# Will this change to a Trainium2 kernel pass its check?

The kernel runs 3 model parts in a row (unet, mamba780, pythia1b) on the 8 cores of one Trainium2 chip. It is written with Tile and Bass and kept as a source tree under src/, which a build step joins into one file. The check builds it, runs it in the instruction-level simulator with the race detector on, and compares the outputs with a reference. The source before the change passes.

## The change

~~~diff
--- a/src/common/exchange.py
+++ b/src/common/exchange.py
@@ -14,11 +14,15 @@
     def straight(piece, a, b):
         to_all(k, buf[:, 0:8, a:b], wide[:, a:b], "R p t -> S p R t", arrival(k, n, piece), local)
     k.pool.wait_ge(sem, value - 1)
+    if n == 2:
+        probe(k, "g2")
     straight("A", 0, cut)
     k.pool.wait_ge(sem, value)
     for h in range(2):
         to_all(k, buf[:, 8 + h, 0:width], fold[h : 32 * js : 2, :], "R (j c) t -> S (R c) (j t)", arrival(k, n, "F"), local, j=js)
     straight("B", cut, width)
+    if n == 2:
+        probe_wait(k, "g2")
 def engines(rank):
     mask = get_cc_xor_peer_info(rank, rank).peer_dma_mask
     return [e for e in range(16) if mask >> e & 1]
@@ -47,6 +51,25 @@
         r = arm.logical % CORES
         if r:
             k.pool.wait_ge(k.sem("p2p"), calls * len(engines(r)))
+            k.pool.wait_ge(k.sem("mn.sqa"), 7)
+        else:
+            k.pool.nop()
+DBG = {"g2": [("in.x", 32), ("in.g", 16), ("in.v1", 32), ("in.v", 256), ("in.grp", 1), ("in.pe", 3), ("in.dv", 9)],
+       "p24": [("un.qa", 2), ("un.qd", 3), ("un.cv", 4), ("un.res", 2), ("un.sc", 6), ("un.mx", 12), ("un.st", 10)],
+       "po": [("mc.ac", 5), ("mc.pe", 5), ("mc.dv", 6), ("md.ac", 7), ("md.dv", 9), ("md.pe", 1), ("mf.pe", 5)]}
+def probe(k, name):
+    for arm in k.pool.switch_core_id(n=128):
+        r = arm.logical % CORES
+        if r == 0:
+            k.pool.nop()
+            continue
+        peer = get_cc_xor_peer_info(arm.logical, r)
+        k.pool.remote_sem_update(k.sem(DBG[name][r - 1][0]), k.sem("mn.sqa"), peer.peer_pid, peer.peer_routing_id, 1 << engines(r)[0])
+def probe_wait(k, name):
+    for arm in k.pool.switch_core_id(n=128):
+        if arm.logical % CORES == 0:
+            for r in range(1, CORES):
+                k.pool.wait_ge(k.sem(DBG[name][r - 1][0]), DBG[name][r - 1][1] + 1)
         else:
             k.pool.nop()
 
--- a/src/mamba/output.py
+++ b/src/mamba/output.py
@@ -1,4 +1,4 @@
-from src.common.exchange import to_all
+from src.common.exchange import probe, probe_wait, to_all
 from src.common.kernel import ALU, AXIS, BF
 from src.common.roots import by_act
 from src.common.stream import RING, TURN, ring
@@ -39,8 +39,10 @@
     p.wait_ge(k.sem("mg.sq"), 1)
     to_all(k, s["ssg24"][:].unsqueeze(2), s["ssq"][128 - LAST : 128, 2:3], "R p i -> S p R i", here, sent)
     p.wait_ge(k.sem("mo.p24"), 1)
+    probe(k, "p24")
     for n in range(3):
         to_all(k, s["r24"][:, :, 512 * n : 512 * n + 512], s["p24"][32 * n : 32 * n + LAST, :], "R (h a) c -> S (R a) h c", here, sent, h=2)
+    probe_wait(k, "p24")
 def sum24(k, bank):
     s, pe, v, dv = k.sb, k.pe, k.dve, k.sem("mo.dv24")
     bank_s = bank[:, 12 * LAST : 13 * LAST]
--- a/src/pythia/output.py
+++ b/src/pythia/output.py
@@ -1,4 +1,4 @@
-from src.common.exchange import deal, to_all
+from src.common.exchange import deal, probe, probe_wait, to_all
 from src.common.kernel import ALU, AXIS
 from src.common.stream import RING, TURN, ring
 from src.common.turn import columns, turn
@@ -31,7 +31,9 @@
     v.wait_ge(k.sem("po.pe"), 1)
     v.tensor_copy(s["po"][:].rearrange("p c t -> p (c t)"), bank[:, 0 : TOK * CHUNKS]).then_inc(dv, 1)
     p.wait_ge(dv, 3)
+    probe(k, "po")
     deal(k, s["rv"][:], s["po"][:].rearrange("p c t -> p (c t)"), "R p (S f) -> S p R f", k.sem("po.r"), k.sem("mg.l"))
+    probe_wait(k, "po")
 def reduce_dve(k):
     s, v, dv = k.sb, k.dve, k.sem("po.dv")
     v.wait_ge(k.sem("po.r"), 16)
~~~

## Review

The diff adds probe and probe_wait to src/common/exchange.py and reuses semaphores such as in.x, un.qa and mn.sqa. How do to_all, deal and the final wait in this file use semaphores and the Pool queue?

~~~text
$ cat -n src/common/exchange.py | sed -n '1,60p'
1	from concourse.replica_groups import get_cc_xor_peer_info
2	from src.common.kernel import CORES
3	PIECES = 64
4	def to_all(k, dst, src, pattern, arrived, local, **sizes):
5	    return k.pool.remote_dma_broadcast_einops(dst, src, remote_sem=arrived, local_sem=local, repeat=pattern, sizes=sizes or None)
6	def deal(k, dst, src, pattern, arrived, local):
7	    return k.pool.remote_dma_broadcast_einops(dst, src, remote_sem=arrived, local_sem=local, rearrange=pattern)
8	def arrival(k, n, piece):
9	    return k.sem(f"ag{n % 2}{piece}")
10	def gather160(k, n, buf, wide, fold, cut, sem, value):
11	    width = wide.shape[1]
12	    js = width // 128
13	    local = k.sem(f"agl{n}")
14	    def straight(piece, a, b):
15	        to_all(k, buf[:, 0:8, a:b], wide[:, a:b], "R p t -> S p R t", arrival(k, n, piece), local)
16	    k.pool.wait_ge(sem, value - 1)
17	    straight("A", 0, cut)
18	    k.pool.wait_ge(sem, value)
19	    for h in range(2):
20	        to_all(k, buf[:, 8 + h, 0:width], fold[h : 32 * js : 2, :], "R (j c) t -> S (R c) (j t)", arrival(k, n, "F"), local, j=js)
21	    straight("B", cut, width)
22	def engines(rank):
23	    mask = get_cc_xor_peer_info(rank, rank).peer_dma_mask
24	    return [e for e in range(16) if mask >> e & 1]
25	GAIN = sum(len(engines(r)) for r in range(1, CORES))
26	def to_rank0(k, moves, sem):
27	    for arm in k.pool.switch_core_id(n=128):
28	        r = arm.logical % CORES
29	        if r == 0:
30	            k.pool.nop()
31	            continue
32	        peer = get_cc_xor_peer_info(arm.logical, r)
33	        assert peer.peer_dma_mask == sum(1 << e for e in engines(r))
34	        todo = moves(r)
35	        for i, (dst, src) in enumerate(todo):
36	            mask = sum(1 << e for e in engines(r)[i :: len(todo)])
37	            k.pool.remote_dma(dst, src, k.sem(sem), k.sem("p2p"), peer.peer_pid, peer.peer_routing_id, mask)
38	def on_rank0_wait(k, sem, value, ready):
39	    for arm in k.pool.switch_core_id(n=128):
40	        if arm.logical % CORES == 0:
41	            k.pool.wait_ge(k.sem(sem), value)
42	        else:
43	            k.pool.nop()
44	    k.pool.nop().then_inc(k.sem(ready), 1)
45	def sends_done(k, calls):
46	    for arm in k.pool.switch_core_id(n=128):
47	        r = arm.logical % CORES
48	        if r:
49	            k.pool.wait_ge(k.sem("p2p"), calls * len(engines(r)))
50	        else:
51	            k.pool.nop()
~~~

The lines show that sends_done waits on p2p and to_rank0 sends with p2p as local semaphore; the added probe sends with mn.sqa as local semaphore. From the diff's names: which lines increment or wait on mn.sqa and on the un.*, mc.*, md.* and mf.* semaphores in DBG?

~~~text
$ grep -rnE 'mn\.sq|un\.(qa|qd|cv|res|sc|mx|st)"|m[cdf]\.(ac|pe|dv)"' src
src/mamba/norm.py:6:SPLIT = (("mn.sqd", range(0, 6)), ("mn.sqa", range(6, 10)))
src/mamba/norm.py:13:        k.dve.tensor_tensor(sq[:, ch], y[:, ch], y[:, ch], ALU.mult).then_inc(k.sem("mn.sqd"), 1)
src/mamba/norm.py:15:        k.act.activation(sq[:, ch], y[:, ch], ACT.Square).then_inc(k.sem("mn.sqa"), 1)
src/mamba/decay.py:5:    s, v, a, dv, ac = k.sb, k.dve, k.act, k.sem("md.dv"), k.sem("md.ac")
src/mamba/decay.py:29:    s, pe, v, a, dv, ac = k.sb, k.pe, k.dve, k.act, k.sem("md.dv"), k.sem("md.ac")
src/mamba/decay.py:32:    pe.matmul(bank[:, 18:36], s["ones_f"][:], s["da"][:]).then_inc(k.sem("md.pe"), 1)
src/mamba/decay.py:33:    v.wait_ge(k.sem("md.pe"), 1)
src/mamba/decay.py:43:    s, pe, a, fp, fa = k.sb, k.pe, k.act, k.sem("mf.pe"), k.sem("mf.ac")
src/mamba/decay.py:46:        pe.wait_ge(k.sem("md.dv"), 9)
src/mamba/conv.py:8:    k.dve.memset(k.sb["uS"][:, :, 0:LEFT], 0.0).then_inc(k.sem("mc.dv"), 1)
src/mamba/conv.py:13:    v.tensor_tensor(k.sb["uS"][:, x, LEFT : LEFT + 384], k.ps[1 + x][:, 0:384], k.sb["Rb"][:], ALU.mult).then_inc(k.sem("mc.dv"), 1)
src/mamba/conv.py:16:    pe.wait_ge(k.sem("mc.dv"), 2 + PLACE[x])
src/mamba/conv.py:20:    mm.then_inc(k.sem("mc.pe"), 1)
src/mamba/conv.py:24:    a.wait_ge(k.sem("mc.pe"), 1 + x)
src/mamba/conv.py:25:    a.activation(out, k.ps[1 + x][:, 0:384], ACT.Silu).then_inc(k.sem("mc.ac"), 1)
src/mamba/ssd.py:9:    pe.wait_ge(k.sem("mc.ac"), 2)
src/mamba/ssd.py:18:        v.wait_ge(k.sem("mf.ac"), 6 * c + 6)
src/mamba/ssd.py:24:    pe.wait_ge(k.sem("mc.ac"), 5)
src/mamba/ssd.py:42:    v.wait_ge(k.sem("md.ac"), 7)
src/schedule.py:103:    k.pe.wait_ge(k.sem("mf.ac"), 16)
src/schedule.py:107:    k.pe.wait_ge(k.sem("mf.ac"), 18)
src/unet/conv.py:9:    pe, cv = k.pe, k.sem("un.cv")
src/unet/conv.py:60:    vec, v, cv = k.sb["vec"], k.dve, k.sem("un.cv")
src/unet/conv.py:72:    s, vec, v, cv, dv = k.sb, k.sb["vec"], k.dve, k.sem("un.cv"), k.sem("un.res")
src/unet/attention.py:12:        pe.wait_ge(k.sem("un.qa"), 1)
src/unet/attention.py:13:        pe.wait_ge(k.sem("un.qd"), 1)
src/unet/attention.py:15:        pe.wait_ge(k.sem("un.qa"), 2)
src/unet/attention.py:16:        pe.wait_ge(k.sem("un.qd"), 2)
src/unet/attention.py:18:        pe.wait_ge(k.sem("un.mx"), 2 * t - 2)
src/unet/attention.py:22:    pe.matmul(hi[:], q[64:128, at : at + 128], key[64:128, :]).then_inc(k.sem("un.sc"), 1)
src/unet/attention.py:25:    v.wait_ge(k.sem("un.sc"), t + 1)
src/unet/attention.py:28:        v.tensor_reduce(k.sb["negm"][:, head, col : col + 1], k.ps[bank][:], AXIS.X, ALU.max, negate=True).then_inc(k.sem("un.mx"), 1)
src/unet/attention.py:35:    k.pe.wait_ge(k.sem("un.mx"), value)
src/unet/attention.py:38:    mm.then_inc(k.sem("un.st"), 1)
src/unet/attention.py:47:        pe.wait_ge(k.sem("un.qa"), 2)
src/unet/attention.py:48:        pe.wait_ge(k.sem("un.qd"), 2)
src/unet/attention.py:50:        pe.wait_ge(k.sem("un.qd"), 3)
src/unet/attention.py:56:    mm.then_inc(k.sem("un.st"), 1)
src/unet/attention.py:58:        a.wait_ge(k.sem("un.st"), 5)
src/unet/attention.py:60:    a.wait_ge(k.sem("un.st"), 2 + rt if rt < 3 else 6)
(49 lines in all)
~~~

The grep showed mn.sqa incremented at src/mamba/norm.py:15 by the activation engine, and probe adds local increments to it; line 6 ties it to range(6, 10). Which wait reads mn.sqa, at what value, and can probe increments meet it early?

~~~text
$ cat -n src/mamba/norm.py | sed -n '1,60p'
1	from src.common.exchange import arrival
2	from src.common.kernel import ACT, ALU
3	from src.common.roots import by_pool
4	from src.mamba.config import CH, CHUNKS, EPS
5	GATHER = 4
6	SPLIT = (("mn.sqd", range(0, 6)), ("mn.sqa", range(6, 10)))
7	def squares(k):
8	    y, sq = k.sb["yT"], k.sb["sq"]
9	    for eng in (k.dve, k.act):
10	        for piece, value in (("A", 48), ("F", 96), ("B", 48)):
11	            eng.wait_ge(arrival(k, GATHER, piece), value)
12	    for ch in SPLIT[0][1]:
13	        k.dve.tensor_tensor(sq[:, ch], y[:, ch], y[:, ch], ALU.mult).then_inc(k.sem("mn.sqd"), 1)
14	    for ch in SPLIT[1][1]:
15	        k.act.activation(sq[:, ch], y[:, ch], ACT.Square).then_inc(k.sem("mn.sqa"), 1)
16	def sums(k, bank):
17	    s, pe, v, tp, dv = k.sb, k.pe, k.dve, k.sem("mn.pe"), k.sem("mn.dv")
18	    for name, chunks in SPLIT:
19	        pe.wait_ge(k.sem(name), len(chunks))
20	    for i in range(3):
21	        for ch in range(CHUNKS):
22	            mm = pe.matmul(bank[:, i : i + 1], s["sq"][:, ch, 128 * i : 128 * i + 128], s["wcol"][:, ch : ch + 1], start=(ch == 0), stop=(ch == 9))
23	    mm.then_inc(tp, 1)
24	    v.wait_ge(tp, 1)
25	    v.tensor_scalar(s["rst"][:], bank[:, 0:3], 1.0 / CH, EPS, ALU.mult, ALU.add).then_inc(dv, 1)
26	    k.pool.wait_ge(dv, 1)
27	    by_pool(k, s["rst"][:]).then_inc(k.sem("mn.pool"), 1)
28	def spread(k, bank):
29	    s, pe, tp = k.sb, k.pe, k.sem("mn.pe")
30	    pe.wait_ge(k.sem("mn.pool"), 1)
31	    for i in range(3):
32	        mm = pe.matmul(bank[:, 128 * i : 128 * i + 128], s["rst"][:, i : i + 1].to_broadcast([128, 128]), s["eye"][:])
33	    mm.then_inc(tp, 1)
34	    k.dve.wait_ge(tp, 2)
35	    k.dve.tensor_copy(s["Rb"][:], bank[:, 0:384]).then_inc(k.sem("mn.dv"), 1)
~~~

The same grep left open the order of the probes against the engines that use mn.sqa and the DBG semaphores. Where does src/schedule.py place gather160 with n equal to 2 and the norm?

~~~text
$ cat -n src/schedule.py | sed -n '1,80p'
1	from concourse import mybir
2	from src.common import arena, stream
3	from src.common.exchange import GAIN, PIECES, arrival, on_rank0_wait, sends_done
4	from src.common.kernel import BF
5	from src.common.warm import warm
6	from src.common.tables import EXP, GELU, SILU, SQRT, load_table
7	from src.mamba import conv as m_conv, decay, gate, norm, output as m_output, plan as mamba, prep, proj, rows, ssd
8	from src.pythia import attention as p_attention, ffn, norm as p_norm, output as p_output, plan as pythia, prep as p_prep, qkv as p_qkv
9	from src.unet import attention, conv, load, output, plan as unet
10	from src.unet.config import TAPS
11	def after_gather(k, n, eng=None):
12	    (eng or k.sp).wait_ge(k.sem(f"agl{n}"), PIECES)
13	def unet_layer(k):
14	    load.dmas(k)
15	    stream.issue(k, unet.L_C1, unet.taps(k, 1, TAPS[:2]))
16	    q, key = unet.query_key(k, "q"), unet.query_key(k, "k")
17	    load.turn(k)
18	    prep.columns_begin(k)
19	    rows.squares_begin(k)
20	    prep.masks(k)
21	    conv.block1(k)
22	    load.late_dmas(k)
23	    k.act.wait_ge(arrival(k, 0, "B"), 16)
24	    prep.dmas(k)
25	    warm(k, 22, k.ps[7])
26	    conv.convolve1(k)
27	    after_gather(k, 0)
28	    stream.issue(k, unet.L_C2, unet.taps(k, 2, TAPS) + q[:1])
29	    conv.block2(k)
30	    after_gather(k, 1)
31	    stream.issue(k, unet.L_K, key[:1] + q[1:] + key[1:])
32	    after_gather(k, 1, k.act)
33	    stream.issue_by(k.act, k.sem("w.v"), unet.value(k))
34	    stream.issue_by(k.act, k.sem("w.o"), unet.out(k))
35	    warm(k, 20, k.ps[0])
36	    conv.convolve2(k)
37	    after_gather(k, 1, k.pool)
38	    stream.issue_by(k.pool, k.sem("w.qkv"), pythia.attention(k, "q"))
39	    conv.block3(k)
40	    after_gather(k, 2)
41	    stream.issue(k, mamba.L_U, mamba.loads(k))
42	    stream.issue(k, pythia.L_KP, pythia.early(k))
43	    stream.issue(k, mamba.L_O, mamba.output_loads(k))
44	    after_gather(k, 2, k.pool)
45	    stream.issue_by(k.pool, k.sem("w.dt"), mamba.dt_loads(k))
46	    prep.columns(k, k.ps[7])
47	    prep.diagonals(k)
48	    warm(k, 18, k.ps[5])
49	    attention.run(k, p_prep.dmas)
50	    conv.send(k, 3, "gB")
51	    prep.gains(k)
52	    k.pe.wait_ge(k.sem("un.h"), 8)
53	    warm(k, 14, k.ps[5])
54	    output.project(k)
55	    p_prep.columns(k, k.ps[5])
56	    p_prep.keys(k, (k.ps[0], k.ps[1]), k.ps[7])
57	def mamba_stream(k, y0):
58	    after_gather(k, 4)
59	    stream.issue(k, pythia.L_VP, pythia.values(k) + pythia.up(k, 0) + pythia.up(k, 1))
60	    output.own_rows(k, y0)
61	    k.sp.wait_ge(k.sem("mj.pe"), 8)
62	    stream.issue(k, pythia.L_DN0, pythia.down(k, 0))
63	def mamba_layer(k, y0):
64	    b = k.ps
65	    k.pe.wait_ge(k.sem("pk.ac"), 6)
66	    output.turn_rows(k)
67	    norm.squares(k)
68	    proj.first(k, (b[3], b[1], b[2]))
69	    proj.dt(k, b[0])
70	    norm.sums(k, b[7])
71	    proj.channels(k, b[4], 128)
72	    decay.steps(k, b[0])
73	    proj.channels(k, b[5], 256)
74	    decay.cumulate(k, b[0])
75	    decay.fades(k, 0, b[7])
76	    norm.spread(k, b[6])
77	    m_conv.pad(k)
78	    decay.fades(k, 1, b[0])
79	    for x in (2, 0, 1, 3, 4):
80	        m_conv.scale(k, x)
~~~

norm.py:18-19 makes the tensor engine wait for mn.sqa at 4, the four increments of line 15; a probe increment would meet it after three. Schedule.py showed norm.sums, but the placing of the probes is still open. Where is remote_sem_update defined?

~~~text
$ grep -rnE remote_sem_update lib/concourse
(library or docs, not printed)
~~~

The earlier lines of src/schedule.py stop inside mamba_layer with the placing of sends_done not shown. In which order does the rest of mamba_layer run?

~~~text
$ cat -n src/schedule.py | sed -n '80,158p'
80	        m_conv.scale(k, x)
81	    decay.fades(k, 2, b[7])
82	    m_conv.taps(k, 0)
83	    decay.fades(k, 3, b[0])
84	    m_conv.taps(k, 1)
85	    decay.fades(k, 4, b[7])
86	    proj.gate(k, b[6], 2, "mn.dv", 2)
87	    gate.copy_z(k, 2, b[6])
88	    k.pool.wait_ge(k.sem("mj.pe"), 6)
89	    rows.residual(k)
90	    output.send_rows(k, y0)
91	    stream.issue_by(k.pool, k.sem("w.qkv"), pythia.attention(k, "kv"))
92	    rows.repeat(k)
93	    for x in (2, 3, 4):
94	        m_conv.taps(k, x)
95	    load_table(k, SILU)
96	    for x in range(5):
97	        m_conv.activate(k, x)
98	    ssd.link(k, b[7])
99	    proj.gate(k, b[6], 1, "mg.z", 1)
100	    gate.copy_z(k, 1, b[6])
101	    ssd.turn(k)
102	    ssd.values(k)
103	    k.pe.wait_ge(k.sem("mf.ac"), 16)
104	    proj.gate(k, b[6], 0, "mg.z", 2)
105	    gate.copy_z(k, 0, b[6])
106	    gate.silu(k, 2)
107	    k.pe.wait_ge(k.sem("mf.ac"), 18)
108	    ssd.states(k, b[7], b[0])
109	    for c in (1, 0):
110	        gate.silu(k, c)
111	    ssd.inside(k, 2, b[4])
112	    rows.spread(k, 0, b[1])
113	    rows.spread(k, 1, b[2])
114	    ssd.carried(k, 2, b[7])
115	    gate.gate(k, 2, b[4])
116	    ssd.inside(k, 1, b[5])
117	    ssd.carried_pe(k, 1, b[0])
118	    ssd.inside(k, 0, b[3])
119	    rows.spread(k, 2, b[1], (k.sem("mr.rx"), 1))
120	    gate.turn(k, 2, b[6])
121	    ssd.carried_dve(k, 1, b[0])
122	    m_output.partial24(k, b[7])
123	    k.pe.wait_ge(k.sem("mg.t"), 2)
124	    k.pe.wait_ge(k.sem("ms.dv"), 13)
125	    m_output.residual_rows(k, b[4], b[6])
126	    gate.gate(k, 1, b[5])
127	    rows.partial_pe(k, 0, b[7], (k.sem("mo.p24"), 1))
128	    rows.partial_pe(k, 1, b[5], (k.sem("mg.dv"), 2))
129	    p_prep.gains(k)
130	    rows.copy(k, 0, b[7])
131	    rows.copy(k, 1, b[5])
132	    m_output.residual_turn(k, b[0])
133	    gate.turn(k, 1, b[1])
134	    gate.gate(k, 0, b[3])
135	    rows.partial_pe(k, 2, b[4], (k.sem("mo.x"), 3))
136	    gate.turn(k, 0, b[2])
137	    rows.copy(k, 2, b[4])
138	    rows.squares_send(k)
139	    rows.partial_pe(k, 3, b[0], (k.sem("mo.x"), 4))
140	    rows.copy(k, 3, b[0])
141	    load_table(k, SQRT)
142	    rows.partial_pe(k, 4, b[3], (k.sem("mg.out"), 3))
143	    rows.copy(k, 4, b[3])
144	def pythia_layer(k):
145	    b = k.ps
146	    k.sp.wait_ge(k.sem("mo.xp"), 1)
147	    k.sp.wait_ge(k.sem("mo.l"), 64)
148	    stream.issue(k, pythia.L_PO, pythia.out(k) + pythia.down(k, 1))
149	    m_output.sum24(k, b[6])
150	    rows.partial_send(k, 0)
151	    rows.partial_pe(k, 5, b[1], (k.sem("mg.t"), 3))
152	    rows.copy(k, 5, b[1])
153	    rows.partial_send(k, 1)
154	    p_norm.mean(k, b[6][:, 312:336])
155	    rows.partial_pe(k, 6, b[2], (k.sem("mg.t"), 4))
156	    rows.copy(k, 6, b[2])
157	    rows.squares_scale(k)
158	    p_norm.variance(k, b[6][:, 336:360])
~~~

Still open from the diff is who else counts the receiving semaphores on rank 0. Which lines name the in.* semaphores, gather160 and the two output exchanges with their values?

~~~text
$ grep -rnE '"in\.(x|g|v1|v|grp|pe|dv)"|gather160\(|def exchange|p24"|clear|conv\.send|def send' src
src/mamba/output.py:37:    a.copy(s["p24"][:], bank[0:96, :]).then_inc(k.sem("mo.p24"), 1)
src/mamba/output.py:41:    p.wait_ge(k.sem("mo.p24"), 1)
src/mamba/output.py:43:        to_all(k, s["r24"][:, :, 512 * n : 512 * n + 512], s["p24"][32 * n : 32 * n + LAST, :], "R (h a) c -> S (R a) h c", here, sent, h=2)
src/mamba/rows.py:70:def send(k, dram, j):
src/mamba/plan.py:14:PLAN += pack("UG", 15360, [("p24", (96, 512), BF)])
src/pythia/output.py:29:def send(k, bank):
src/schedule.py:50:    conv.send(k, 3, "gB")
src/schedule.py:127:    rows.partial_pe(k, 0, b[7], (k.sem("mo.p24"), 1))
src/common/exchange.py:10:def gather160(k, n, buf, wide, fold, cut, sem, value):
src/common/exchange.py:45:def sends_done(k, calls):
src/unet/output.py:15:    gather160(k, 4, s["yT"], s["x0"][:, 0:384], s["x1"], CUT, y, 2)
src/unet/output.py:29:def send_rows(k, dram):
src/unet/conv.py:41:def send(k, n, buf):
src/unet/conv.py:42:    gather160(k, n, k.sb[buf], k.sb["h0"][:], k.sb["h1"], CUT, k.sem("un.h"), 2 * n + 2)
src/unet/conv.py:46:    v.wait_ge(k.sem("in.pe"), 1)
src/unet/conv.py:47:    k.pe.wait_ge(k.sem("in.grp"), 1)
src/unet/conv.py:62:    v.wait_ge(k.sem("in.dv"), 9)
src/unet/load.py:11:    s, ins, ld = k.sb, k.ins, k.sem("in.x")
src/unet/load.py:16:    k.sp.dma_start(out=s["groups_f"][:], in_=table[:, 128:640]).then_inc(k.sem("in.g"), 16)
src/unet/load.py:18:        k.act.dma_start(out=s["vrow"][i : i + 1, :], in_=ins[f"unet_{name}"].unsqueeze(0)).then_inc(k.sem("in.v1"), 16)
src/unet/load.py:21:    k.act.wait_ge(k.sem("in.g"), 16)
src/unet/load.py:22:    k.act.copy(s["groups"][:], s["groups_f"][:]).then_inc(k.sem("in.grp"), 1)
src/unet/load.py:24:    s, ins, lv = k.sb, k.ins, k.sem("in.v")
src/unet/load.py:43:    ld, dv, tp = k.sem("in.x"), k.sem("in.dv"), k.sem("in.pe")
src/unet/load.py:58:    s, v, pe, dv, tp = k.sb, k.dve, k.pe, k.sem("in.dv"), k.sem("in.pe")
src/unet/load.py:60:    v.wait_ge(k.sem("in.v1"), 32)
src/unet/load.py:68:    s, v, pe, dv, tp = k.sb, k.dve, k.pe, k.sem("in.dv"), k.sem("in.pe")
src/unet/load.py:70:    v.wait_ge(k.sem("in.v"), 16 * (NV - 2 + 8))
src/unet/qkv.py:36:    a.wait_ge(k.sem("in.dv"), 9)
~~~

schedule.py lines 18-39 place block1 to block3 before the mamba norm, and conv.py:41-42 shows how the gather is sent. The library grep pointed to bass.py line 788 and tile.py lines 1217-1237. Which lines of the detector stub name local increments or a semaphore race?

~~~text
$ grep -rnE 'def remote_sem_update|local_sem|incremented by|semaphore race|[Ss]em(aphore)?Race|unordered' lib/concourse/race_detector.pyi
(library or docs, not printed)
~~~

Lines 1217-1237 of tile.py are the wrapper of the call used by the probe. What does that wrapper state of the local semaphore and its amount?

~~~text
$ cat -n lib/concourse/tile.py | sed -n '1215,1256p'
(library or docs, not printed)
~~~

The src grep showed conv.py:46, 47 and 62 waiting on in.pe, in.grp and in.dv, with the gather at line 42. Which waits stand before the n equal 2 gather, so that rank 0's in.* counts may be final when a probe lands?

~~~text
$ cat -n src/unet/conv.py | sed -n '38,97p'
38	    a.activation(s["h0"][:], src0, func, bias=s["gn_bi"][:, 0:1], scale=s["gn_sc"][:, 0:1]).then_inc(h, 1)
39	    a.wait_ge(k.sem("gn.dv"), DVE_STEPS * n + 20)
40	    a.activation(s["h1"][:], src1, func, bias=s["gn_bi"][:, 1:2], scale=s["gn_sc"][:, 1:2]).then_inc(h, 1)
41	def send(k, n, buf):
42	    gather160(k, n, k.sb[buf], k.sb["h0"][:], k.sb["h1"], CUT, k.sem("un.h"), 2 * n + 2)
43	def block1(k):
44	    s, vec, v, a = k.sb, k.sb["vec"], k.dve, k.act
45	    wide, fold = k.ps[0][:].bitcast(BF)[:, 0:512], k.ps[1][:].bitcast(BF)[:, 0:128]
46	    v.wait_ge(k.sem("in.pe"), 1)
47	    k.pe.wait_ge(k.sem("in.grp"), 1)
48	    moments_both(k, 0, wide, fold)
49	    load.first_vectors(k)
50	    combine(k, 0, vec[:, G1], vec[:, B1], vec[:, ZERO])
51	    a.wait_ge(k.sem("gn.dv"), 2)
52	    a.copy(s["x0"][:], wide)
53	    a.copy(s["x1"][:], fold)
54	    activate(k, 0, wide, fold, ACT.Silu)
55	    send(k, 0, "gA")
56	def convolve1(k):
57	    ready = [loaded(k, L_C1), loaded(k, L_C1 + 1), (k.sem("w.c1"), 48)]
58	    convolve(k, 0, k.sb["wc1"], ready, k.sb["gA"], k.ps[4], k.ps[5], load.vectors)
59	def block2(k):
60	    vec, v, cv = k.sb["vec"], k.dve, k.sem("un.cv")
61	    wide, fold = k.ps[4][:], k.ps[5][:, 0:128]
62	    v.wait_ge(k.sem("in.dv"), 9)
63	    for a, src in enumerate((wide, fold)):
64	        v.wait_ge(cv, 1 + a)
65	        moments(k, 1, a, src, vec[:, S1])
66	    combine(k, 1, vec[:, G2], vec[:, B2], vec[:, S1])
67	    activate(k, 1, wide, fold, ACT.Silu)
68	    send(k, 1, "gB")
69	def convolve2(k):
70	    convolve(k, 1, k.sb["wc2"], [loaded(k, L_C2 + n) for n in range(3)], k.sb["gB"], k.ps[2], k.ps[3])
71	def block3(k):
72	    s, vec, v, cv, dv = k.sb, k.sb["vec"], k.dve, k.sem("un.cv"), k.sem("un.res")
73	    v.wait_ge(k.sem("un.h"), 2)
74	    for a, (out, bank, x) in enumerate((("xn0", k.ps[2][:], "x0"), ("xn1", k.ps[3][:, 0:128], "x1"))):
75	        v.wait_ge(cv, 3 + a)
76	        v.scalar_tensor_tensor(s[out][:], bank, vec[:, S2, a : a + 1], s[x][:], ALU.add, ALU.add).then_inc(dv, 1)
77	        v.wait_ge(dv, 1 + a)
78	        moments(k, 2, a, s[out][:], vec[:, ZERO])
79	    combine(k, 2, vec[:, GA], vec[:, BA], vec[:, ZERO])
80	    activate(k, 2, s["xn0"][:], s["xn1"][:], ACT.Identity)
81	    send(k, 2, "gA")
~~~

tile.py's wrapper describes the signal's release and passes the local semaphore on, but did not show the amount. Block2 waits for in.dv at 9 before gather 1, and block3 follows. Does the detector stub, where the grep pointed to lines 42, 102 and 225, declare a semaphore race apart from a data race?

~~~text
$ cat -n lib/concourse/race_detector.pyi | sed -n '1,80p'
(library or docs, not printed)
~~~

The kind of failure depends on how increments from two sources at one wait are judged. What do the docs say of unordered increments, of overtaken waits and of semaphore races?

~~~text
$ grep -rnE '[Ss]emaphore ?[Rr]ace|unordered|race detector|local_sem|different (engines|increments|producers)' docs
(library or docs, not printed)
~~~

The stub declares SemaphoreRace beside the other race classes, but neither it nor the documentation hits showed how overtaken counts are judged, so that stays open. The decisive lines are exchange.py's probe and norm.py:15 and 19. Does the check report the wait on mn.sqa, which probe's extra increment can meet?

## Verdict

1. The change adds a data-less signal from ranks 1 to 7 to rank 0 around three exchanges. Each names mn.sqa as local semaphore, and the final wait asks for 7, consistent with four squares and three probes if a probe adds 1; the amount was not shown.
2. Before, only src/mamba/norm.py:15 incremented mn.sqa, once for each of four chunks (range(6, 10), line 6). The tensor engine waits for 4 at line 19, then reads sq at line 22.
3. Now probe g2 is sent in gather 2, from block3 (schedule.py:39), before norm.squares (line 67). On ranks 1 to 7 its increment and three activations already make 4. The wait can pass before the fourth activation, so chunk 9 is unguarded. This hazard likely fires and weighs most; a data race on sq is the other name it could bear.
4. Receiving side of g2: a sender passed un.h at 5, so it needed gather 1 (convolve2 reads gB), and rank 0's block2 waits for in.dv at 9 (conv.py:62) before sending it. An early meeting of in.dv is closed; the other in.* counts were not all followed.
5. Rank 0's un.*, mc.*, md.* and mf.* counts at p24 and po remain open: signals there may meet waits early, and whether the counts in DBG are the full ones was not checked.
6. A deadlock is less likely, since the probes stand before each send and rank 0 waits after its own.

Forecast: semaphore race.

## The check

~~~text
tile_stack_unet_mamba780_pythia1b.py: 39 modules, 1893 lines
E   concourse.bass_interp.WorkerRaceCondition: Worker process crashed during simulation: 2 (exit code 1), 3 (exit code 1), 4 (exit code 1), 5 (exit code 1), 6 (exit code 1), 8 (exit code 1)
E   Worker 2 raised bass_rust.SemaphoreRace: PE (I-2424) waits for semaphore $138 mn_sqa >= 4, which can be met by Pool (I-999) (incremented it to 1), Activation (I-2328) (incremented it to 2), Activation (I-2329) (incremented it to 3), Activation (I-2330) (incremented it to 4) and also by Activation (I-2328) (incremented it to 2), Activation (I-2329) (incremented it to 3), Activation (I-2330) (incremented it to 4), Activation (I-2331) (incremented it to 5): on hardware the wait may pass after either.
E   (The other workers' errors are in this exception's `raised`, and on stderr.)
1 failed
~~~

## Finding the cause

The output names PE (I-2424) waiting for mn_sqa at 4, met by Pool (I-999) plus three activations. The diff's probe passes k.sem("mn.sqa"). How does the kernel object create a semaphore from a name, and is there a limit on new names?

~~~text
$ grep -rnE 'def sem|alloc_semaphore|semaphore|sems|p2p|sends_done|g2sig' src
src/schedule.py:3:from src.common.exchange import GAIN, PIECES, arrival, on_rank0_wait, sends_done
src/schedule.py:204:    sends_done(k, 4)
src/common/exchange.py:41:            k.pool.remote_dma(dst, src, k.sem(sem), k.sem("p2p"), peer.peer_pid, peer.peer_routing_id, mask)
src/common/exchange.py:49:def sends_done(k, calls):
src/common/exchange.py:53:            k.pool.wait_ge(k.sem("p2p"), calls * len(engines(r)))
src/common/kernel.py:19:        self.sb, self.ps, self.sems, self._rank = Placed(), Placed(), {}, {}
src/common/kernel.py:20:    def sem(self, name):
src/common/kernel.py:21:        if name not in self.sems:
src/common/kernel.py:22:            self.sems[name] = self.tc.alloc_semaphore(name.replace(".", "_"))
src/common/kernel.py:23:        return self.sems[name]
~~~

kernel.py:20-23 allocates a semaphore the first time a name is used, so a new name is possible in the source; no limit was shown there. The change reuses existing names, perhaps for want of numbers. Which library lines define alloc_semaphore and report an exhausted supply?

~~~text
$ grep -rnE 'def alloc_semaphore|[Oo]ut of semaphores|no free semaphore|NUM_SEMAPHORES|num_semaphores|semaphores (left|available)' lib/concourse
(library or docs, not printed)
~~~

Beside the supply, the names in use matter: a new local name needs a free number. Does check.log print other workers' errors?

~~~text
$ grep -rnE 'SemaphoreRace|RaceCondition|\$[0-9]+ [a-z]|semaphore' check.log
29:bass_rust.SemaphoreRace: PE (I-2424) waits for semaphore $138 mn_sqa >= 4, which can be met by Pool (I-995) (incremented it to 1), Activation (I-2328) (incremented it to 2), Activation (I-2329) (incremented it to 3), Activation (I-2330) (incremented it to 4) and also by Activation (I-2328) (incremented it to 2), Act
43:bass_rust.SemaphoreRace: PE (I-2424) waits for semaphore $138 mn_sqa >= 4, which can be met by Pool (I-991) (incremented it to 1), Activation (I-2328) (incremented it to 2), Activation (I-2329) (incremented it to 3), Activation (I-2330) (incremented it to 4) and also by Activation (I-2328) (incremented it to 2), Act
57:bass_rust.SemaphoreRace: PE (I-2424) waits for semaphore $138 mn_sqa >= 4, which can be met by Pool (I-993) (incremented it to 1), Activation (I-2328) (incremented it to 2), Activation (I-2329) (incremented it to 3), Activation (I-2330) (incremented it to 4) and also by Activation (I-2328) (incremented it to 2), Act
71:bass_rust.SemaphoreRace: PE (I-2424) waits for semaphore $138 mn_sqa >= 4, which can be met by Pool (I-1003) (incremented it to 1), Activation (I-2328) (incremented it to 2), Activation (I-2329) (incremented it to 3), Activation (I-2330) (incremented it to 4) and also by Activation (I-2328) (incremented it to 2), Ac
85:bass_rust.SemaphoreRace: PE (I-2424) waits for semaphore $138 mn_sqa >= 4, which can be met by Pool (I-999) (incremented it to 1), Activation (I-2328) (incremented it to 2), Activation (I-2329) (incremented it to 3), Activation (I-2330) (incremented it to 4) and also by Activation (I-2328) (incremented it to 2), Act
99:bass_rust.SemaphoreRace: PE (I-2424) waits for semaphore $138 mn_sqa >= 4, which can be met by Pool (I-1001) (incremented it to 1), Activation (I-2328) (incremented it to 2), Activation (I-2329) (incremented it to 3), Activation (I-2330) (incremented it to 4) and also by Activation (I-2328) (incremented it to 2), Ac
113:E   concourse.bass_interp.WorkerRaceCondition: Worker process crashed during simulation: 2 (exit code 1), 3 (exit code 1), 4 (exit code 1), 5 (exit code 1), 6 (exit code 1), 8 (exit code 1)
114:E   Worker 2 raised bass_rust.SemaphoreRace: PE (I-2424) waits for semaphore $138 mn_sqa >= 4, which can be met by Pool (I-999) (incremented it to 1), Activation (I-2328) (incremented it to 2), Activation (I-2329) (incremented it to 3), Activation (I-2330) (incremented it to 4) and also by Activation (I-2328) (incr
~~~

The src grep printed schedule.py:204 as the place of sends_done with 4 calls. What stands around it, and does a wait follow?

~~~text
$ cat -n src/schedule.py | sed -n '159,210p'
159	    load_table(k, EXP)
160	    rows.partial_pe(k, 7, b[7], rows.copied(k, 0))
161	    rows.partial_pe(k, 8, b[5], rows.copied(k, 1))
162	    p_norm.affine(k, 0, "ha")
163	    p_norm.affine(k, 1, "hm")
164	    p_output.begin(k)
165	    k.pe.wait_ge(*rows.copied(k, 2))
166	    for i, out in enumerate((b[4][:, 0:48], b[4][:, 48:96], b[6][:, 0:48])):
167	        p_qkv.project(k, i, out)
168	    rows.copy(k, 7, b[7])
169	    rows.copy(k, 8, b[5])
170	    rows.partial_send(k, 2)
171	    k.pe.wait_ge(*rows.copied(k, 3))
172	    p_qkv.finish(k, b[4][:, 0:96], b[6][:, 0:48], b[0])
173	    k.pe.wait_ge(*rows.copied(k, 5))
174	    p_attention.scores(k, b[3], b[1])
175	    p_attention.softmax(k, b[1])
176	    ffn.up(k, b[0], range(0, 4))
177	    k.pe.wait_ge(k.sem("pq.dv"), 3)
178	    p_attention.turn(k, b[3], b[4])
179	    p_attention.mix(k, b[6])
180	    ffn.up(k, b[0], range(4, 8))
181	    load_table(k, GELU)
182	    ffn.gelu(k, b[0])
183	    p_output.partial(k, b[1])
184	    p_output.send(k, b[1])
185	    on_rank0_wait(k, "un.rows", GAIN, "y0.ok")
186	def last_rows(k, y1):
187	    b = k.ps
188	    rows.finish(k, 0, b[2], rows.copied(k, 8))
189	    rows.send(k, y1[0], 0)
190	    rows.finish(k, 1, b[5])
191	    rows.send(k, y1[1], 1)
192	    rows.finish(k, 2, b[7])
193	    p_output.reduce_dve(k)
194	    rows.send(k, y1[2], 2)
195	    p_output.rows(k, b[0])
196	    for j in range(3):
197	        k.pool.wait_ge(k.sem(f"mo.own{j}"), 48)
198	        on_rank0_wait(k, f"mo.rows{j}", GAIN, f"y1.{j}")
199	    k.pool.wait_ge(k.sem("po.y"), 16)
200	    for n in range(5):
201	        k.pool.wait_ge(k.sem(f"agl{n}"), PIECES)
202	    k.pool.wait_ge(k.sem("mg.l"), 16 * 6)
203	    k.pool.wait_ge(k.sem("mr.l"), 16 * 9)
204	    sends_done(k, 4)
205	def store(k, out, dram):
206	    with k.tc.If(k.rank(k.sp) == 0):
207	        k.nc.sync.dma_start(out=out, in_=dram)
208	def run(k):
209	    arena.place(k, unet.PLAN)
210	    arena.place(k, mamba.PLAN)
~~~

Line 204 is the last Pool wait, and sends_done is where p2p is awaited; the grep showed it at exchange.py:53. The rank 0 counts in DBG stay open. Do the increments of in.x, in.g, in.v1, in.v, in.pe and in.dv in load.py add up to the DBG values?

~~~text
$ cat -n src/unet/load.py | sed -n '8,85p'
8	from src.unet.plan import taps
9	NV = len(VECTORS)
10	def dmas(k):
11	    s, ins, ld = k.sb, k.ins, k.sem("in.x")
12	    table = k.nc.inline_tensor(first_table(), name="first_table")
13	    k.act.dma_start(out=s["eye"][:], in_=table[:, 0:128]).then_inc(ld, 16)
14	    k.pool.remote_dma_hostgen_rebase()
15	    k.sp.dma_start(out=s["xt"][:], in_=ins["unet_x"].rearrange("(i p) c -> p i c", p=128)).then_inc(ld, 16)
16	    k.sp.dma_start(out=s["groups_f"][:], in_=table[:, 128:640]).then_inc(k.sem("in.g"), 16)
17	    for i, name in enumerate(VECTORS[:2]):
18	        k.act.dma_start(out=s["vrow"][i : i + 1, :], in_=ins[f"unet_{name}"].unsqueeze(0)).then_inc(k.sem("in.v1"), 16)
19	    load_table(k, SILU)
20	    issue_by(k.act, k.sem("w.c1"), taps(k, 1, TAPS[2:])[0])
21	    k.act.wait_ge(k.sem("in.g"), 16)
22	    k.act.copy(s["groups"][:], s["groups_f"][:]).then_inc(k.sem("in.grp"), 1)
23	def late_dmas(k):
24	    s, ins, lv = k.sb, k.ins, k.sem("in.v")
25	    for i, name in enumerate(VECTORS[2:], 2):
26	        row = ins[f"unet_{name}"]
27	        row = row if name == "time" else row.unsqueeze(0)
28	        k.act.dma_start(out=s["vrow"][i : i + 1, :], in_=row).then_inc(lv, 16)
29	    odd = k.rank(k.act) % 2
30	    for i, x in enumerate("qk"):
31	        row = ins[f"unet_b_{x}"].unsqueeze(0)
32	        k.act.dma_start(out=s["brow"][2 * i : 2 * i + 1, :], in_=row[:, bass.ds(odd * 192, 128)]).then_inc(lv, 16)
33	        for half in (0, 64):
34	            k.act.dma_start(out=s["brow"][2 * i + 1 : 2 * i + 2, half : half + 64], in_=row[:, 128:192]).then_inc(lv, 16)
35	    row = ins["unet_b_v"].unsqueeze(0)
36	    k.act.dma_start(out=s["brv"][:, 0:128], in_=row[:, bass.ds(odd * 192, 128)]).then_inc(lv, 16)
37	    k.act.dma_start(out=s["brv"][:, 128:160], in_=row[:, bass.ds(odd * 32 + 128, 32)]).then_inc(lv, 16)
38	def four(k, n):
39	    src = k.sb["vrow"][0:n, 128:160].unsqueeze(1).to_broadcast([n, 4, 32])
40	    return k.dve.tensor_copy(k.sb["vrow4"][0:n].rearrange("p (j c) -> p j c", j=4), src)
41	def turn(k):
42	    s, v, pe = k.sb, k.dve, k.pe
43	    ld, dv, tp = k.sem("in.x"), k.sem("in.dv"), k.sem("in.pe")
44	    v.memset(s["ones_bf"][:], 1.0)
45	    v.memset(s["inv64"][:], 1.0 / 64)
46	    v.memset(s["neghalf"][:], -0.5)
47	    v.memset(s["warm"][:], 0.0)
48	    v.memset(s["vec"][:, ZERO, :], 0.0)
49	    v.wait_ge(ld, 32)
50	    v.tensor_copy(s["eye_bf"][:], s["eye"][:]).then_inc(dv, 1)
51	    wide, fold, eye = k.ps[0][:].bitcast(BF), k.ps[1][:].bitcast(BF), s["eye_bf"]
52	    pe.wait_ge(dv, 1)
53	    turn_blocks(k, [(dst, s["xt"][:, i, 0:128]) for i, dst in enumerate(columns(wide, 4))])
54	    for i in range(4):
55	        mm = pe.transpose(fold[32 * i : 32 * i + 32, 0:128], s["xt"][:, i, 128:160], eye[:], tile_position=(0, 32 * i))
56	    mm.then_inc(tp, 1)
57	def first_vectors(k):
58	    s, v, pe, dv, tp = k.sb, k.dve, k.pe, k.sem("in.dv"), k.sem("in.pe")
59	    cols = k.ps[2][:].bitcast(BF)
60	    v.wait_ge(k.sem("in.v1"), 32)
61	    four(k, 2).then_inc(dv, 1)
62	    pe.wait_ge(dv, 2)
63	    turn_blocks(k, [(cols[:, 0:2], s["vrow"][0:2, 0:128]), (cols[:, 16:18], s["vrow4"][0:2])]).then_inc(tp, 1)
64	    v.wait_ge(tp, 2)
65	    for tile in range(2):
66	        v.tensor_copy(s["vec"][:, 0:2, tile], cols[:, 16 * tile : 16 * tile + 2]).then_inc(dv, 1)
67	def vectors(k):
68	    s, v, pe, dv, tp = k.sb, k.dve, k.pe, k.sem("in.dv"), k.sem("in.pe")
69	    cols = k.ps[2][:].bitcast(BF)
70	    v.wait_ge(k.sem("in.v"), 16 * (NV - 2 + 8))
71	    four(k, NV).then_inc(dv, 1)
72	    pe.wait_ge(dv, 5)
73	    turn_blocks(k, [(cols[:, 0:NV], s["vrow"][0:NV, 0:128]), (cols[:, 16 : 16 + NV], s["vrow4"][0:NV]), (cols[:, 32:36], s["brow"][:])])
74	    pe.matmul(k.ps[3][:, 0:160], s["ones_bf"][0:1, :], s["brv"][:]).then_inc(tp, 1)
75	    v.wait_ge(tp, 3)
76	    for tile in range(2):
77	        v.tensor_copy(s["vec"][:, 2:NV, tile], cols[:, 16 * tile + 2 : 16 * tile + NV]).then_inc(dv, 1)
78	    v.tensor_copy(s["bcol"][:], cols[:, 32:36])
79	    v.tensor_copy(s["bvb"][:], k.ps[3][:, 0:160]).then_inc(dv, 1)
80	    v.wait_ge(dv, 8)
81	    v.tensor_scalar(s["bcol"][:, 0:2], s["bcol"][:, 0:2], 0.125, None, ALU.mult)
82	    v.tensor_tensor(s["vec"][:, S1], s["vec"][:, S1], s["vec"][:, TIME], ALU.add).then_inc(dv, 1)
~~~

Next open are the un.* values of DBG for p24. Attention.py waits were printed at 12 to 60. How many increments do un.sc, un.mx and un.st get there, against 6, 12 and 10?

~~~text
$ cat -n src/unet/attention.py | sed -n '1,80p'
1	from src.common.exchange import PIECES
2	from src.common.kernel import ACT, ALU, AXIS
3	from src.common.tables import EXP_LN, load_table
4	from src.unet import qkv
5	RING = ((6, 7), (0, 1))
6	TURNED = ((2, 3), (4, 5))
7	def score(k, t):
8	    pe, s = k.pe, k.sb
9	    lo, hi = (k.ps[b] for b in RING[t % 2])
10	    q, key, at = (s["q0"], s["k0"], 128 * t) if t < 4 else (s["qs"], s["ks"], 128 * (t - 4))
11	    if t == 0:
12	        pe.wait_ge(k.sem("un.qa"), 1)
13	        pe.wait_ge(k.sem("un.qd"), 1)
14	    elif t == 4:
15	        pe.wait_ge(k.sem("un.qa"), 2)
16	        pe.wait_ge(k.sem("un.qd"), 2)
17	    if t >= 2:
18	        pe.wait_ge(k.sem("un.mx"), 2 * t - 2)
19	    if t == 5:
20	        pe.wait_ge(k.sem("un.ex"), 1)
21	    pe.matmul(lo[:], q[0:64, at : at + 128], key[0:64, :])
22	    pe.matmul(hi[:], q[64:128, at : at + 128], key[64:128, :]).then_inc(k.sem("un.sc"), 1)
23	def maximum(k, t):
24	    v = k.dve
25	    v.wait_ge(k.sem("un.sc"), t + 1)
26	    for i, bank in enumerate(RING[t % 2]):
27	        head, col = (i, t) if t < 4 else (2, t - 4 + 2 * i)
28	        v.tensor_reduce(k.sb["negm"][:, head, col : col + 1], k.ps[bank][:], AXIS.X, ALU.max, negate=True).then_inc(k.sem("un.mx"), 1)
29	def spread(k, bank, base, head, cols):
30	    for i, col in enumerate(cols):
31	        lhs = k.sb["negm"][:, head, col : col + 1].to_broadcast([128, 64])
32	        mm = k.pe.matmul(bank[base : base + 64, 128 * i : 128 * i + 128], lhs, k.sb["eye_bf"][:], tile_position=(0, base))
33	    return mm
34	def minus_max(k, bank, rows, value):
35	    k.pe.wait_ge(k.sem("un.mx"), value)
36	    for base, head, cols in rows:
37	        mm = spread(k, bank, base, head, cols)
38	    mm.then_inc(k.sem("un.st"), 1)
39	def scores_t(k, bank, cols, base, key, q, mrow):
40	    rows = slice(base, base + 64)
41	    k.pe.matmul(bank[:, cols], key[rows], q[rows], start=True, stop=False)
42	    return k.pe.matmul(bank[:, cols], k.sb["inv64"][rows], mrow[rows], start=False, stop=True)
43	def own(k, rt):
44	    pe, a, s, ex = k.pe, k.act, k.sb, k.sem("un.ex")
45	    if rt == 0:
46	        pe.wait_ge(ex, 1)
47	        pe.wait_ge(k.sem("un.qa"), 2)
48	        pe.wait_ge(k.sem("un.qd"), 2)
49	    elif rt == 1:
50	        pe.wait_ge(k.sem("un.qd"), 3)
51	    else:
52	        pe.wait_ge(ex, 2 * rt - 1)
53	    r = slice(128 * rt, 128 * rt + 128)
54	    for i, b in enumerate(TURNED[rt % 2]):
55	        mm = scores_t(k, k.ps[b], slice(0, 512), 64 * i, s["k0"][:, r], s["q0"][:], s["mrow"][:])
56	    mm.then_inc(k.sem("un.st"), 1)
57	    if rt == 3:
58	        a.wait_ge(k.sem("un.st"), 5)
59	        a.copy(s["mrowc"][:], k.ps[6][:, 0:256]).then_inc(ex, 1)
60	    a.wait_ge(k.sem("un.st"), 2 + rt if rt < 3 else 6)
61	    for i, b in enumerate(TURNED[rt % 2]):
62	        a.activation(s["pt"][:, i, rt], k.ps[b][:], ACT.Exp).then_inc(ex, 1)
63	def shared(k, pair):
64	    pe, a, s, ex = k.pe, k.act, k.sb, k.sem("un.ex")
65	    pe.wait_ge(ex, 8 if pair == 0 else 10)
66	    for rt in range(2):
67	        for half in range(2):
68	            r = slice(256 * pair + 128 * rt, 256 * pair + 128 * rt + 128)
69	            bank, cols = k.ps[TURNED[pair][half]], slice(256 * rt, 256 * rt + 256)
70	            mm = scores_t(k, bank, cols, 64 * half, s["ks"][:, r], s["qs"][:], s["mrowc"][:])
71	    mm.then_inc(k.sem("un.st"), 1)
72	    a.wait_ge(k.sem("un.st"), 7 + pair)
73	    for half in range(2):
74	        src = k.ps[TURNED[pair][half]][:].rearrange("p (r t) -> p r t", r=2)
75	        a.activation(s["ptc"][:, 2 * pair : 2 * pair + 2, 256 * half : 256 * half + 256], src, ACT.Exp).then_inc(ex, 1)
76	def mix_own(k, rt):
77	    k.pe.wait_ge(k.sem("un.ex"), 2 * rt + 3 if rt < 3 else 10)
78	    if rt == 0:
79	        k.pe.wait_ge(k.sem("un.mx"), 12)
80	    for bank in (0, 1):
~~~

Last open group is that of po. The grep showed decay.py:5-46 using md.dv, md.ac, md.pe, mf.pe and mf.ac. How many increments do md.ac, md.dv and mf.pe get, against 7, 9 and 5?

~~~text
$ cat -n src/mamba/decay.py | sed -n '1,62p'
1	from src.common.kernel import ACT, ALU
2	def blocks(ap):
3	    return ap.rearrange("p (c h) -> p c h", c=3)
4	def steps(k, bank):
5	    s, v, a, dv, ac = k.sb, k.dve, k.act, k.sem("md.dv"), k.sem("md.ac")
6	    a.wait_ge(k.sem("mp.dv"), 5)
7	    a.activation(s["na"][:], s["b18"][:, 6:12], ACT.Exp).then_inc(ac, 1)
8	    v.wait_ge(k.sem("mj.pe"), 6)
9	    v.wait_ge(k.sem("mn.pool"), 1)
10	    v.tensor_tensor(blocks(s["dx"][:]), blocks(bank[:, 0:18]), s["rst"][:].unsqueeze(2).to_broadcast([128, 3, 6]), ALU.mult).then_inc(dv, 1)
11	    v.wait_ge(dv, 1)
12	    v.tensor_tensor(blocks(s["dx"][:]), blocks(s["dx"][:]), s["b18"][:, 0:6].unsqueeze(1).to_broadcast([128, 3, 6]), ALU.add).then_inc(dv, 1)
13	    a.wait_ge(dv, 2)
14	    a.activation(s["dl"][:], s["dx"][:], ACT.Abs).then_inc(ac, 1)
15	    a.wait_ge(ac, 2)
16	    a.activation(s["dl"][:], s["dl"][:], ACT.Exp, scale=-1.0).then_inc(ac, 1)
17	    a.wait_ge(ac, 3)
18	    a.activation(s["dl"][:], s["dl"][:], ACT.Ln, bias=1.0).then_inc(ac, 1)
19	    v.wait_ge(ac, 4)
20	    v.scalar_tensor_tensor(s["dt"][:], s["dx"][:], 0.0, s["dl"][:], ALU.max, ALU.add).then_inc(dv, 1)
21	    v.wait_ge(dv, 3)
22	    na = s["na"][:].unsqueeze(1).to_broadcast([128, 3, 6])
23	    v.scalar_tensor_tensor(blocks(s["da"][:]), blocks(s["dt"][:]), -1.0, na, ALU.mult, ALU.mult).then_inc(dv, 1)
24	    v.wait_ge(dv, 4)
25	    v.tensor_copy(s["dah"][:], s["da"][:]).then_inc(dv, 1)
26	    v.wait_ge(dv, 5)
27	    v.tensor_tensor(s["dal"][:], s["da"][:], s["dah"][:], ALU.subtract).then_inc(dv, 1)
28	def cumulate(k, bank):
29	    s, pe, v, a, dv, ac = k.sb, k.pe, k.dve, k.act, k.sem("md.dv"), k.sem("md.ac")
30	    pe.wait_ge(dv, 4)
31	    pe.matmul(bank[:, 0:18], s["tri"][:], s["da"][:])
32	    pe.matmul(bank[:, 18:36], s["ones_f"][:], s["da"][:]).then_inc(k.sem("md.pe"), 1)
33	    v.wait_ge(k.sem("md.pe"), 1)
34	    v.tensor_scalar(s["nrl"][:], bank[:, 0:18], -1.0, None, ALU.mult).then_inc(dv, 1)
35	    v.tensor_copy(s["tot"][:], bank[:, 18:36]).then_inc(dv, 1)
36	    v.wait_ge(dv, 8)
37	    v.tensor_tensor(s["de"][:], s["tot"][:], s["nrl"][:], ALU.add).then_inc(dv, 1)
38	    a.wait_ge(dv, 9)
39	    a.activation(s["er"][:], s["nrl"][:], ACT.Exp, scale=-1.0).then_inc(ac, 1)
40	    a.activation(s["de"][:], s["de"][:], ACT.Exp).then_inc(ac, 1)
41	    a.activation(s["et"][:], s["tot"][:], ACT.Exp).then_inc(ac, 1)
42	def fades(k, g, bank):
43	    s, pe, a, fp, fa = k.sb, k.pe, k.act, k.sem("mf.pe"), k.sem("mf.ac")
44	    n = 4 if g < 4 else 2
45	    if g == 0:
46	        pe.wait_ge(k.sem("md.dv"), 9)
47	    elif g >= 2:
48	        pe.wait_ge(fa, 4 * (g - 1))
49	    pe.matmul(bank[:, 0 : 128 * n], s["eye_bf"][:], s["mask4"][:, 0 : 128 * n], start=True, stop=False)
50	    for i in range(n):
51	        q = 4 * g + i
52	        for term in ("dah", "dal"):
53	            mm = pe.matmul(bank[:, 128 * i : 128 * i + 128], s[term][:, q : q + 1].to_broadcast([128, 128]), s["tri_bf"][:], start=False,
54	                           stop=(i == n - 1 and term == "dal"))
55	    mm.then_inc(fp, 1)
56	    a.wait_ge(fp, g + 1)
57	    for i in range(n):
58	        q = 4 * g + i
59	        a.activation(s["E"][:, q], bank[:, 128 * i : 128 * i + 128], ACT.Exp, bias=s["nrl"][:, q : q + 1]).then_inc(fa, 1)
~~~

The rank 0 counts agree where read: load.py gives in.x 32, in.dv 9 and in.pe 3; attention.py gives un.sc 6 and un.mx 12; decay.py gives md.ac 7, md.dv 9 and one mf.pe increment for each fades. un.st was not counted in full. Does the kernel pass once probe counts its local completions on p2p?

The message says that PE waits for mn_sqa at 4 and that Pool plus three activations, or four activations by the later counts, can meet it. The wait is src/mamba/norm.py:19; the activations are the four of line 15, and its matmuls read sq at line 22. The changed probe passes mn.sqa as local semaphore of remote_sem_update. On ranks 1 to 7 the g2 probe, sent in gather 2, raises mn.sqa to 1 before norm.squares runs. The fourth square raises it to 5, so PE may pass after the third and read chunk 9 unguarded. The added probe line set it off. Moving the local count to p2p, awaited in sends_done after the sends, leaves mn.sqa to norm.py; its total grows by one for each of the three probes.

~~~diff
--- a/src/common/exchange.py
+++ b/src/common/exchange.py
@@ -50,8 +50,7 @@
     for arm in k.pool.switch_core_id(n=128):
         r = arm.logical % CORES
         if r:
-            k.pool.wait_ge(k.sem("p2p"), calls * len(engines(r)))
-            k.pool.wait_ge(k.sem("mn.sqa"), 7)
+            k.pool.wait_ge(k.sem("p2p"), calls * len(engines(r)) + len(DBG))
         else:
             k.pool.nop()
 DBG = {"g2": [("in.x", 32), ("in.g", 16), ("in.v1", 32), ("in.v", 256), ("in.grp", 1), ("in.pe", 3), ("in.dv", 9)],
@@ -64,7 +63,7 @@
             k.pool.nop()
             continue
         peer = get_cc_xor_peer_info(arm.logical, r)
-        k.pool.remote_sem_update(k.sem(DBG[name][r - 1][0]), k.sem("mn.sqa"), peer.peer_pid, peer.peer_routing_id, 1 << engines(r)[0])
+        k.pool.remote_sem_update(k.sem(DBG[name][r - 1][0]), k.sem("p2p"), peer.peer_pid, peer.peer_routing_id, 1 << engines(r)[0])
 def probe_wait(k, name):
     for arm in k.pool.switch_core_id(n=128):
         if arm.logical % CORES == 0:
~~~

The SemaphoreRace on mn_sqa likely goes away and the kernel likely passes, because p2p has its wait only in sends_done, at the full total. A remaining risk is a rank 0 count in DBG that was not read, such as un.st or mc.pe.

~~~text
tile_stack_unet_mamba780_pythia1b.py: 39 modules, 1892 lines
Relative error of output 0 in the simulator: 2.766e-03
Relative error of output 1 in the simulator: 4.697e-03
Relative error of output 2 in the simulator: 5.477e-03
1 passed
~~~

The fix was run again with one part left out at a time (lines of the changed kernel):
- src/common/exchange.py:53: needed; without it: E   concourse.bass_interp.WorkerRaceCondition: Worker process crashed during simulation: 2 (exit code 1), 3 (exit code 1), 4 (exit code 1), 5 (exit code 1), 6 (exit code 1), 7 (exit code 1), 8 (exit c
- src/common/exchange.py:67: needed; without it: E   concourse.bass_interp.WorkerRaceCondition: Worker process crashed during simulation: 2 (exit code 1), 3 (exit code 1), 4 (exit code 1), 5 (exit code 1), 6 (exit code 1), 7 (exit code 1), 8 (exit c

## Why

The added probe in src/common/exchange.py names mn.sqa as its local semaphore. In src/mamba/norm.py four activations (line 15) also increment mn.sqa, and PE waits for 4 (line 19) before its matmuls read sq. The check raised SemaphoreRace on worker 2: that wait could be met by a Pool increment and three activations, or by all four activations. In the first case the fourth square was not assured before the read. With the local count on p2p and sends_done waiting for three more, the kernel passed; with the edit of line 53 or of line 67 left out, a WorkerRaceCondition was raised, its inner text cut off.

In these runs, PE's wait for four held where mn.sqa counted the four squares alone, and failed where a Pool increment from a probe could stand in for one.

Read before the verdict: src/common/exchange.py:1-60, src/mamba/norm.py:1-60, src/schedule.py:1-80, src/schedule.py:80-158, lib/concourse/tile.py:1215-1256, src/unet/conv.py:38-97, lib/concourse/race_detector.pyi:1-80.
